# Will this change to a Trainium2 kernel pass its check?

The kernel runs 3 model parts in a row (wan, longf, mobilellm) on the 8 cores of one Trainium2 chip. It is written with Tile and Bass and kept as a source tree under src/, which a build step joins into one file. The check builds it, runs it in the instruction-level simulator with the race detector on, and compares the outputs with a reference. The source before the change passes.

## The change

~~~diff
--- a/src/common/order.py
+++ b/src/common/order.py
@@ -5,10 +5,12 @@
 def chain(*stages):
     for s in stages:
         yield from s
-def first(n, stage):
-    for _ in range(n):
-        next(stage, None)
-        yield
+def play(*steps):
+    for stage, n in steps:
+        if n is None:
+            drain(stage)
+        for _ in range(n or 0):
+            next(stage, None)
 def along(main, *lanes):
     owed = [0.0] * len(lanes)
     for step, _ in enumerate(main):
--- a/src/common/residual.py
+++ b/src/common/residual.py
@@ -1,20 +1,22 @@
 LAG = 3
 def share_and_add(ctx, name, part_buf, recv_buf, chunks, product, finish, ahead, add):
-    net, lines, sent = ctx.net, ctx.net.pair_lines(chunks), []
+    net, lines, sent, late = ctx.net, ctx.net.pair_lines(chunks), [], None
+    def send(c, ps):
+        part, recv = ctx.arena.next(part_buf), ctx.arena.next(recv_buf)
+        finish(c, part, ps)
+        sent.append((recv, net.swap(f"{name}.{c}", recv, part, lines[c])))
+        ahead(c, part)
     def join(c):
         recv, t = sent[c]
         net.land(t, ctx.nc.vector)
         add(c, recv)
         net.retire(f"{name}.{c}", ctx.nc.vector)
-    for c in range(chunks):
-        part, recv = ctx.arena.next(part_buf), ctx.arena.next(recv_buf)
-        finish(c, part, product(c))
-        sent.append((recv, net.swap(f"{name}.{c}", recv, part, lines[c])))
-        ahead(c, part)
-        if c >= LAG:
-            join(c - LAG)
-        yield
-    for c in range(max(0, chunks - LAG), chunks):
-        join(c)
+    for c in range(chunks + 1 + LAG):
+        ps = product(c) if c < chunks else None
+        if late is not None:
+            send(c - 1, late)
+        late = ps
+        if c > LAG:
+            join(c - LAG - 1)
         yield
 
--- a/src/wan/attention.py
+++ b/src/wan/attention.py
@@ -27,7 +27,10 @@
         if j == 0:
             out[g] = ctx.banks.take(AV, (128, 4, 128), F32)
         accumulate(nc, out[g][:, j, :], [(v[:, 128 * i:128 * i + 128], pT[u][:, b, :]) for b, v in enumerate(values)])
+    def keep(u):
+        t, i = divmod(u, HEADS)
         if i in (3, 5):
-            nc.vector.tensor_add(mix[t][:, 4 * g:4 * g + j + 1, :], out[g][:, 0:j + 1, :], wide(vec.col("b_v", 4 * g, j + 1), 128))
-    yield from pipeline(2 * HEADS, (0, scores), (1, weights), (2, turn), (3, sums))
+            g, n = i // 4, i % 4 + 1
+            nc.vector.tensor_add(mix[t][:, 4 * g:4 * g + n, :], out[g][:, 0:n, :], wide(vec.col("b_v", 4 * g, n), 128))
+    yield from pipeline(2 * HEADS, (0, scores), (1, weights), (2, turn), (4, keep), (3, sums))
 
--- a/src/wan/cross.py
+++ b/src/wan/cross.py
@@ -4,26 +4,35 @@
 from src.common.tables import LN_EXP
 from src.common.types import ACT, ALU, AXIS, F32
 from src.common.vectors import wide
-from src.wan.config import KT
-from src.wan.proj import query_scale, row_sums
+from src.wan.config import HEADS, KT
+from src.wan.proj import query_scale
 S, TR, AV, ACC = (4, 5, 6, 7), (3,), (2,), (0, 1)
 def queries(ctx, t, xb, cq, stat, stat_in):
     nc, a, vec = ctx.nc, ctx.arena, ctx.vecs["wan"]
-    sq = a.next("csq")
-    for g, n in ((0, 4), (1, 2)):
-        ps = ctx.banks.take(ACC, (128, n, 128), F32)
+    sq, ps = a.next("csq"), {}
+    def products(g, n):
+        ps[g] = ctx.banks.take(ACC, (128, n, 128), F32)
         for j in range(n):
             i = 4 * g + j
             w = ctx.stream.get(f"w_cq.{i // 3}", shape=(12, 384))
             at = 128 * (i % 3)
-            accumulate(nc, ps[:, j, :], [(w[:, k, at:at + 128], xb[:, k, :]) for k in range(KT)])
-            if j == 1 and g == 0:
-                yield
+            accumulate(nc, ps[g][:, j, :], [(w[:, k, at:at + 128], xb[:, k, :]) for k in range(KT)])
+    def keep(g, n):
         rows = slice(4 * g, 4 * g + n)
-        nc.vector.tensor_add(cq[:, rows, :], ps[:], wide(vec.col("b_cq", 4 * g, n), 128))
+        nc.vector.tensor_add(cq[:, rows, :], ps[g][:], wide(vec.col("b_cq", 4 * g, n), 128))
         nc.scalar.activation(sq[:, rows, :], cq[:, rows, :], ACT.Square)
-        yield
-    ctx.sums[t] = row_sums(ctx, ACC, f"cq{t}", sq, stat, stat_in, [slice(0, 128)])
+    products(0, 4)
+    yield
+    products(1, 2)
+    keep(0, 4)
+    yield
+    keep(1, 2)
+    yield
+    ps = ctx.banks.take(ACC, (128, 1), F32)
+    accumulate(nc, ps[:], [(sq[:, i, :], ctx.consts.ones[:, 0:1]) for i in range(HEADS)])
+    yield
+    nc.vector.tensor_copy(stat[:], ps[:])
+    ctx.sums[t] = ctx.net.swap(f"cq{t}", stat_in, stat)
     yield
 def attend(ctx, t, cq, stat, stat_in, rc, mix):
     nc, a, vec = ctx.nc, ctx.arena, ctx.vecs["wan"]
@@ -32,9 +41,12 @@
         ps[u], st[u] = ctx.banks.take(S, (128, 2, 256), F32), a.next("st")
         for j in range(2):
             nc.tensor.matmul(ps[u][:, j, :], cq[:, 2 * u + j, :], ck[:, 2 * u + j, :], start=True, stop=True)
+    yield
+    for u in range(3):
         nc.vector.tensor_reduce(st[u][:, 0:2], ps[u][:], axis=AXIS.X, op=ALU.max, negate=True)
     yield
     query_scale(ctx, f"cq{t}", ctx.sums[t], stat, stat_in, rc)
+    yield
     def weights(u):
         p[u] = a.next("p")
         nc.vector.tensor_scalar(st[u][:, 2:4], st[u][:, 0:2], rc[:], None, op0=ALU.mult)
@@ -55,8 +67,9 @@
         for j in range(2):
             i = 2 * u + j
             accumulate(nc, out[g][:, i - 4 * g, :], [(cv[:, b, 128 * i:128 * i + 128], pT[u][:, 2 * j + b, :]) for b in range(2)])
+    def keep(u):
         if u:
-            n = 4 if u == 1 else 2
+            g, n = u // 2, 4 if u == 1 else 2
             nc.vector.tensor_add(mix[:, 4 * g:4 * g + n, :], out[g][:, 0:n, :], wide(vec.col("b_cv", 4 * g, n), 128))
-    yield from pipeline(3, (0, weights), (1, turn), (2, sums))
+    yield from pipeline(3, (0, weights), (1, turn), (3, keep), (2, sums))
 
--- a/src/wan/ffn.py
+++ b/src/wan/ffn.py
@@ -13,8 +13,8 @@
     h = a["h2T"]
     ps = ctx.banks.take((3,), (128, 128), F32)
     column_sums(ctx, ps[:], [xb[:, k, :] for k in range(KT)])
+    yield
     nc.scalar.mul(mean[:], ps[:], 1.0 / D)
-    yield
     for c in range(3):
         rows = slice(4 * c, 4 * c + 4)
         nc.vector.tensor_sub(cen[:, rows, :], res[:, rows, :], mean[:].unsqueeze(1).broadcast_to([128, 4, 128]))
@@ -22,6 +22,7 @@
     yield
     ps = ctx.banks.take((3,), (128, 128), F32)
     column_sums(ctx, ps[:], [sq[:, k, :] for k in range(KT)])
+    yield
     rsqrt(ctx, rstd[:], ps[:], D, EPS)
     yield
     for c in range(3):
@@ -29,7 +30,7 @@
         nc.vector.tensor_mul(cen[:, rows, :], cen[:, rows, :], rstd[:].unsqueeze(1).broadcast_to([128, 4, 128]))
         for k in range(4 * c, 4 * c + 4):
             nc.vector.tensor_scalar(h[:, t, k, :], cen[:, k, :], a["mod_plus"][:, 1, k:k + 1], mod(ctx, 3, k), op0=ALU.mult, op1=ALU.add)
-    yield
+        yield
 def up(ctx, tiles, t=None):
     nc, vec, hid, h = ctx.nc, ctx.vecs["wan"], ctx.arena["hid"], ctx.arena["h2T"]
     for m in tiles:
--- a/src/wan/layer.py
+++ b/src/wan/layer.py
@@ -1,4 +1,4 @@
-from src.common.order import along, chain, drain
+from src.common.order import drain, play
 from src.wan import attention, cross, ffn, ln1, mod, proj, reduce, source, start
 from src.wan.config import HEADS, T
 from src.wan.proj import TURN
@@ -8,8 +8,9 @@
     ctx.stream.ahead(3)
     start.source_vectors(ctx)
     start.vectors(ctx)
+    ctx.stream.ahead(4)
     start.memory_rows(ctx)
-    ctx.stream.ahead(6)
+    ctx.stream.ahead(3)
     start.more_vectors(ctx)
     fetch_more()
     ctx.consts.cast()
@@ -27,8 +28,6 @@
     sent = mod.post(ctx)
     start.products(ctx)
     start.source_products(ctx)
-    drain(start.memory(ctx), source.project(ctx))
-    ctx.source_sent = source.send(ctx)
     start.rotary(ctx)
     ln1.residual(ctx, 1, res[1])
     mod.land(ctx, sent)
@@ -67,6 +66,10 @@
     ctx.q_sums = proj.row_sums(ctx, TURN, "q", sq, a["qstat"], a["qstat_in"], [slice(0, 128), slice(128, 256)])
     ctx.arrivals = [*ctx.net.forward(ctx.k_sent), *ctx.net.forward(ctx.v_sent)]
     yield
+def source_positions(ctx):
+    yield from start.memory(ctx)
+    yield from source.project(ctx)
+    ctx.source_sent = source.send(ctx)
 def before_attention(ctx, res):
     proj.query_scale(ctx, "q", ctx.q_sums, ctx.arena["qstat"], ctx.arena["qstat_in"], ctx.arena["rq"])
     ctx.vecs["wan"].turn(TURN)
@@ -80,30 +83,32 @@
     a, net, nc = ctx.arena, ctx.net, ctx.nc
     ctx.k_in, ctx.v_in, ctx.sums = [a.next("k_in") for _ in range(3)], [a.next("v_in") for _ in range(3)], {}
     res = begin(ctx, fetch_more)
-    k = keys(ctx)
-    for _ in range(HEADS + 2):
-        next(k)
-    drain(along(values(ctx), (k, 0, 1)), queries(ctx))
-    drain(before_attention(ctx, res), prepare)
-    ctx.stream.hold(net, ctx.arrivals[-1])
+    k, v, pieces = keys(ctx), values(ctx), before_attention(ctx, res)
+    play((k, HEADS + 2), (v, 2), (k, None), (v, None), (queries(ctx), None), (source_positions(ctx), None), (pieces, None), (prepare, None))
     for t in ctx.arrivals:
         net.land(t, nc.tensor)
     k_tiles = [a["k_own"], *ctx.k_in]
     v_rows = [v[:, t, :] for v in (a["v_own"], *ctx.v_in) for t in range(2)]
     mix, xb, cq, stat, stat_in, rc = ([a.next(n) for _ in range(2)] for n in ("mixT", "xb", "cqT", "cstat", "cstat_in", "rc"))
+    look = attention.attend(ctx, k_tiles, v_rows, mix)
     out = [reduce.attention_out(ctx, t, "w_o", mix[t], res[t], xb[t], 2, "in_o") for t in range(2)]
     query = [cross.queries(ctx, t, xb[t], cq[t], stat[t], stat_in[t]) for t in range(2)]
-    drain(along(attention.attend(ctx, k_tiles, v_rows, mix), (out[0], 9, 1)))
+    play((look, 10), (out[0], 1), (look, 1), (out[0], 1), (look, 1), (out[0], 1), (look, 1), (out[0], 1), (look, 1),
+         (out[0], 1), (look, 1), (out[0], 1), (look, None), (out[0], 1), (query[0], 1))
     for name in ("k_near", "k_far", "k_hop", "v_near", "v_far", "v_hop"):
         net.retire(name, nc.tensor)
     mix2, xb2 = [a.next("mixT") for _ in range(2)], [a.next("xb") for _ in range(2)]
     seek = [cross.attend(ctx, t, cq[t], stat[t], stat_in[t], rc[t], mix2[t]) for t in range(2)]
     out2 = [reduce.attention_out(ctx, t, "w_co", mix2[t], res[t], xb2[t], None, "in_co") for t in range(2)]
-    drain(query[0], along(seek[0], (chain(reduce.add_bias(ctx, res[0], 2), out[1]), 0, 1)))
-    drain(along(out2[0], (chain(query[1], reduce.add_bias(ctx, res[1], 2)), 2, 1)))
-    drain(along(seek[1], (ffn.norm(ctx, 0, res[0], xb2[0]), 0, 1)))
-    drain(along(out2[1], (ffn.up(ctx, range(0, 9), 0), 2, 1.5)))
-    drain(along(ffn.norm(ctx, 1, res[1], xb2[1]), (reduce.add_bias(ctx, res[0], 1), 0, 1)), ffn.up(ctx, range(0, 9), 1),
-          reduce.add_bias(ctx, res[1], 1), ffn.up(ctx, range(9, 18)))
+    norm = [ffn.norm(ctx, t, res[t], xb2[t]) for t in range(2)]
+    play((query[0], 1), (out[1], 1), (query[0], 2), (out[1], 1), (query[0], 1), (out[1], 1), (seek[0], 1), (out[1], 1), (seek[0], 3),
+         (out[1], 1), (seek[0], 1), (out[1], 1), (seek[0], 1), (out[1], 1), (query[1], 1), (seek[0], 1), (query[1], 2), (seek[0], 1),
+         (reduce.add_bias(ctx, res[0], 2), None), (out2[0], 1), (query[1], 1), (out2[0], 1), (query[1], 1), (out2[0], 1), (seek[1], 1), (out2[0], 1),
+         (seek[1], 3), (out2[0], 1), (seek[1], 1), (out2[0], 1), (seek[1], 1), (out2[0], 1), (norm[0], 1), (seek[1], 1), (norm[0], 1),
+         (seek[1], 1), (reduce.add_bias(ctx, res[1], 2), None), (out2[1], 1), (norm[0], 2), (out2[1], 1), (norm[0], 1), (out2[1], 1), (norm[0], 1), (out2[1], 1),
+         (norm[0], 1))
+    up = [ffn.up(ctx, range(18), t) for t in range(2)]
+    play((up[0], 3), (out2[1], 1), (up[0], 1), (out2[1], 1), (up[0], 1), (out2[1], 1), (norm[1], 1), (up[0], 1), (norm[1], 1),
+         (reduce.add_bias(ctx, res[0], 1), None), (up[0], 1), (norm[1], 1), (up[0], 1), (norm[1], None), (up[0], None), (reduce.add_bias(ctx, res[1], 1), None), (up[1], None))
     drain(ffn.down(ctx, res, half_done))
 
--- a/src/wan/plan.py
+++ b/src/wan/plan.py
@@ -10,23 +10,23 @@
         Buf("b_vrows", (16, 128), BF16, s, s), Buf("b_vcols", (128, 16), F32, s, s),
         Buf("e_vrows", (24, 128), BF16, s, "w_mod"), Buf("e_vcols", (128, 24), F32, s, "w_q"),
         Buf("w_vrows", (96, 128), BF16, s, "w_mem"), Buf("w_vcols", (128, 96), F32, s, "w_down"),
-        Buf("s_vrows", (8, 128), BF16, s, "w_mod"), Buf("s_vcols", (128, 8), F32, s, "w_mod"),
-        Buf("bg", (128, 12), F32, s, "w_q"), Buf("gg", (128, 2), F32, s, "w_mod"), Buf("bg_source", (128, 2), F32, s, "w_mod"),
+        Buf("s_vrows", (8, 128), BF16, s, "w_mod"), Buf("s_vcols", (128, 8), F32, s, "w_mem"),
+        Buf("bg", (128, 12), F32, s, "w_q"), Buf("gg", (128, 2), F32, s, "w_mem"), Buf("bg_source", (128, 2), F32, s, "w_mem"),
         Buf("mod_own", (128, 9), F32, s, "w_mod"), Buf("mod_rows", (9, 128), F32, s, "w_mod"),
         Buf("mods_rows", (72, 128), F32, s, "w_mod"), Buf("mods", (128, 72), F32, s, "w_down"),
         Buf("mod_plus", (128, 2, KT), F32, s, "w_up"), Buf("mod_bias", (128, 3, KT), F32, s, "w_down"),
         Buf("x_rows", (128, 2, 1536), BF16, s, "w_mod"), Buf("n_rows", (128, 2, 1536), BF16, s, "w_mod"),
         Buf("bn", (128, 2, 3, 6), F32, s, s), Buf("mv", (128, 2, 2), F32, s, s),
         Buf("nT", (128, 2, KT, 128), BF16, s, "w_mod"),
-        Buf("mem_rows", (128, 2, 1536), BF16, s, "w_mod"), Buf("memT", (128, KT, MEM), BF16, s, "w_mod"),
-        Buf("ck_part", (128, 2, MEM), BF16, s, "w_q"), Buf("cv_part", (128, 2, 192), BF16, s, "w_q"),
-        Buf("ck_sq", (128, 2, MEM), BF16, s, "w_mod"), Buf("ck_sum", (1, MEM), F32, s, "w_q"), Buf("ck_sums", (8, MEM), F32, s, "w_mem"),
+        Buf("mem_rows", (128, 2, 1536), BF16, s, "w_mem"), Buf("memT", (128, KT, MEM), BF16, "w_q", "w_mem"),
+        Buf("ck_part", (128, 2, MEM), BF16, "w_mem", "w_mem"), Buf("cv_part", (128, 2, 192), BF16, "w_mem", "w_mem"),
+        Buf("ck_sq", (128, 2, MEM), BF16, "w_mem", "w_mem"), Buf("ck_sum", (1, MEM), F32, "w_mem", "w_mem"), Buf("ck_sums", (8, MEM), F32, s, "w_mem"),
         Buf("xres", (128, KT, 128), F32, s, "w_down", copies=2),
         Buf("hT", (128, 2, KT, 128), BF16, "w_mod", "w_q"),
         Buf("cs_rows", (128, 2, 2, 64), BF16, s, "w_mod"), Buf("cs_twice", (128, 2, 2, 128), BF16, s, "w_mod"),
         Buf("cosT", (128, T), F32, s, "w_q"), Buf("sinT", (128, T), F32, s, "w_q"),
-        Buf("xg", (128, 2, T), BF16, "w_kv", "w_mem", copies=3), Buf("sq", (128, 6, T), BF16, "w_kv", "w_mem", copies=2),
-        Buf("t1", (128, 2, T), F32, "w_kv", "w_mem", copies=2), Buf("t3", (128, 2, T), F32, "w_kv", "w_mem", copies=3),
+        Buf("xg", (128, 2, T), BF16, "w_kv", "w_q", copies=2), Buf("sq", (128, 6, T), BF16, "w_kv", "w_q"),
+        Buf("t1", (128, 2, T), F32, "w_kv", "w_q", copies=2), Buf("t3", (128, 2, T), F32, "w_kv", "w_kv", copies=3),
         Buf("kstat", (128, T), F32, "w_kv", "w_q"), Buf("kstat_in", (128, T), F32, s, "w_kv"),
         Buf("rk", (128, T), F32, "w_kv", "w_mem", copies=2),
         Buf("qstat", (128, 2), F32, s, "w_down"), Buf("qstat_in", (128, 2), F32, s, "w_down"), Buf("rq", (128, 2), F32, s, "w_down"),
@@ -60,11 +60,11 @@
         out.append(Load(f"{w}.{c}", ((0, 128, (12, n)), None, tall(ins["wan_" + w], slice(384 * c, 384 * c + n)))))
     for c in range(3):
         tall12("w_mod", c)
-    out.append(Load("w_ckv", ((0, 128, (12, 192)), None, tall(ins["wan_w_ck"], slice(0, 192))),
-                    ((12 * 192, 128, (12, 192)), None, tall(ins["wan_w_cv"], slice(0, 192)))))
     for w in ("w_k", "w_v", "w_q"):
         for c in range(2):
             tall12(w, c)
+    out.append(Load("w_ckv", ((0, 128, (12, 192)), None, tall(ins["wan_w_ck"], slice(0, 192))),
+                    ((12 * 192, 128, (12, 192)), None, tall(ins["wan_w_cv"], slice(0, 192)))))
     for w in ("w_o", "w_cq", "w_co"):
         for c in range(2):
             if w == "w_cq":
~~~

## Review

The diff replaces along and most calls of drain in src/wan/layer.py by play lists, whose entries hold a step count or None, and moves memory, source.project and source.send behind queries. In what order did the old layer issue those stages?

~~~text
$ cat -n src/wan/layer.py | sed -n '1,80p'
1	from src.common.order import along, chain, drain
2	from src.wan import attention, cross, ffn, ln1, mod, proj, reduce, source, start
3	from src.wan.config import HEADS, T
4	from src.wan.proj import TURN
5	def begin(ctx, fetch_more):
6	    a = ctx.arena
7	    start.inputs(ctx)
8	    ctx.stream.ahead(3)
9	    start.source_vectors(ctx)
10	    start.vectors(ctx)
11	    start.memory_rows(ctx)
12	    ctx.stream.ahead(6)
13	    start.more_vectors(ctx)
14	    fetch_more()
15	    ctx.consts.cast()
16	    mod.activate(ctx)
17	    for t in range(2):
18	        ln1.stats(ctx, t)
19	    mod.condition(ctx)
20	    part = mod.own_part(ctx)
21	    for t in range(2):
22	        ln1.normalize(ctx, t)
23	        next(part)
24	    res = [a.next("xres") for _ in range(2)]
25	    ln1.residual(ctx, 0, res[0])
26	    drain(part)
27	    sent = mod.post(ctx)
28	    start.products(ctx)
29	    start.source_products(ctx)
30	    drain(start.memory(ctx), source.project(ctx))
31	    ctx.source_sent = source.send(ctx)
32	    start.rotary(ctx)
33	    ln1.residual(ctx, 1, res[1])
34	    mod.land(ctx, sent)
35	    ln1.modulate(ctx)
36	    return res
37	def keys(ctx):
38	    a, nc, vec = ctx.arena, ctx.nc, ctx.vecs["early"]
39	    sq, sums = a.next("sq"), []
40	    def done(j, xg):
41	        t3 = a.next("t3")
42	        proj.rope(ctx, xg, lambda t1, t2: nc.vector.tensor_add(t3[:], t1[:], t2[:]))
43	        sums.append(t3)
44	    yield from proj.heads(ctx, "w_k", lambda k: a["hT"][:, :, k, :], lambda i: vec.col("g_kn", i), lambda i: a["bg"][:, 6 + i:7 + i],
45	                          lambda i: vec.col("b_k", i), sq, done)
46	    t = proj.post_key_sums(ctx, "kstat", sq, "kstat", "kstat_in")
47	    yield
48	    rk = a.next("rk")
49	    proj.key_scale(ctx, "kstat", t, "kstat", "kstat_in", rk)
50	    wide = rk[:].unsqueeze(1).broadcast_to([128, 2, T])
51	    for j in range(3):
52	        nc.vector.tensor_mul(a["k_own"][:, 2 * j:2 * j + 2, :], sums[j][:], wide)
53	    ctx.k_sent = ctx.net.gather("k", *ctx.k_in, a["k_own"])
54	    yield
55	def values(ctx):
56	    a = ctx.arena
57	    yield from proj.values(ctx, "w_v", lambda t, k: a["hT"][:, t, k, :], a["v_own"])
58	    ctx.v_sent = ctx.net.gather("v", *ctx.v_in, a["v_own"])
59	    yield
60	def queries(ctx):
61	    a, nc, vec = ctx.arena, ctx.nc, ctx.vecs["early"]
62	    sq = a.next("sq")
63	    def done(j, xg):
64	        proj.rope(ctx, xg, lambda t1, t2: nc.vector.tensor_add(a["qT"][:, 2 * j:2 * j + 2, :], t1[:], t2[:]))
65	    yield from proj.heads(ctx, "w_q", lambda k: a["hT"][:, :, k, :], lambda i: vec.col("g_qn", i), lambda i: a["bg"][:, i:i + 1],
66	                          lambda i: vec.col("b_q", i), sq, done)
67	    ctx.q_sums = proj.row_sums(ctx, TURN, "q", sq, a["qstat"], a["qstat_in"], [slice(0, 128), slice(128, 256)])
68	    ctx.arrivals = [*ctx.net.forward(ctx.k_sent), *ctx.net.forward(ctx.v_sent)]
69	    yield
70	def before_attention(ctx, res):
71	    proj.query_scale(ctx, "q", ctx.q_sums, ctx.arena["qstat"], ctx.arena["qstat_in"], ctx.arena["rq"])
72	    ctx.vecs["wan"].turn(TURN)
73	    yield
74	    yield from source.finish(ctx, ctx.source_sent)
75	    ctx.net.retire("source", ctx.nc.vector)
76	    mod.biases(ctx)
77	    for r in res:
78	        yield from reduce.add_bias(ctx, r, 0)
79	def run(ctx, fetch_more, prepare, half_done):
80	    a, net, nc = ctx.arena, ctx.net, ctx.nc
~~~

The old begin drained start.memory and source.project, then ran source.send, before keys (lines 30-31); the new code runs them after queries. The diff also shortens lifetimes in src/wan/plan.py for xg, sq, t1, t3 and ck_part, and moves that of memT to w_q and w_mem. What phases do these lifetimes name?

~~~text
$ cat -n src/wan/plan.py | sed -n '1,80p'
1	from src.common.arena import Buf
2	from src.common.stream import Load, tall
3	from src.common.types import BF16, F32
4	from src.wan.config import FF_OWN, KT, MEM, T, UP_TILES
5	STAGES = ["w_start", "w_mod", "w_kv", "w_q", "w_mem", "w_att", "w_cross", "w_ln2", "w_up", "w_down", "w_out"]
6	def bufs():
7	    s = "w_start"
8	    return [
9	        Buf("cond_rows", (12, 128), BF16, s, s), Buf("condT", (128, 12), BF16, s, s),
10	        Buf("b_vrows", (16, 128), BF16, s, s), Buf("b_vcols", (128, 16), F32, s, s),
11	        Buf("e_vrows", (24, 128), BF16, s, "w_mod"), Buf("e_vcols", (128, 24), F32, s, "w_q"),
12	        Buf("w_vrows", (96, 128), BF16, s, "w_mem"), Buf("w_vcols", (128, 96), F32, s, "w_down"),
13	        Buf("s_vrows", (8, 128), BF16, s, "w_mod"), Buf("s_vcols", (128, 8), F32, s, "w_mod"),
14	        Buf("bg", (128, 12), F32, s, "w_q"), Buf("gg", (128, 2), F32, s, "w_mod"), Buf("bg_source", (128, 2), F32, s, "w_mod"),
15	        Buf("mod_own", (128, 9), F32, s, "w_mod"), Buf("mod_rows", (9, 128), F32, s, "w_mod"),
16	        Buf("mods_rows", (72, 128), F32, s, "w_mod"), Buf("mods", (128, 72), F32, s, "w_down"),
17	        Buf("mod_plus", (128, 2, KT), F32, s, "w_up"), Buf("mod_bias", (128, 3, KT), F32, s, "w_down"),
18	        Buf("x_rows", (128, 2, 1536), BF16, s, "w_mod"), Buf("n_rows", (128, 2, 1536), BF16, s, "w_mod"),
19	        Buf("bn", (128, 2, 3, 6), F32, s, s), Buf("mv", (128, 2, 2), F32, s, s),
20	        Buf("nT", (128, 2, KT, 128), BF16, s, "w_mod"),
21	        Buf("mem_rows", (128, 2, 1536), BF16, s, "w_mod"), Buf("memT", (128, KT, MEM), BF16, s, "w_mod"),
22	        Buf("ck_part", (128, 2, MEM), BF16, s, "w_q"), Buf("cv_part", (128, 2, 192), BF16, s, "w_q"),
23	        Buf("ck_sq", (128, 2, MEM), BF16, s, "w_mod"), Buf("ck_sum", (1, MEM), F32, s, "w_q"), Buf("ck_sums", (8, MEM), F32, s, "w_mem"),
24	        Buf("xres", (128, KT, 128), F32, s, "w_down", copies=2),
25	        Buf("hT", (128, 2, KT, 128), BF16, "w_mod", "w_q"),
26	        Buf("cs_rows", (128, 2, 2, 64), BF16, s, "w_mod"), Buf("cs_twice", (128, 2, 2, 128), BF16, s, "w_mod"),
27	        Buf("cosT", (128, T), F32, s, "w_q"), Buf("sinT", (128, T), F32, s, "w_q"),
28	        Buf("xg", (128, 2, T), BF16, "w_kv", "w_mem", copies=3), Buf("sq", (128, 6, T), BF16, "w_kv", "w_mem", copies=2),
29	        Buf("t1", (128, 2, T), F32, "w_kv", "w_mem", copies=2), Buf("t3", (128, 2, T), F32, "w_kv", "w_mem", copies=3),
30	        Buf("kstat", (128, T), F32, "w_kv", "w_q"), Buf("kstat_in", (128, T), F32, s, "w_kv"),
31	        Buf("rk", (128, T), F32, "w_kv", "w_mem", copies=2),
32	        Buf("qstat", (128, 2), F32, s, "w_down"), Buf("qstat_in", (128, 2), F32, s, "w_down"), Buf("rq", (128, 2), F32, s, "w_down"),
33	        Buf("ck", (128, 6, MEM), BF16, s, "w_ln2"), Buf("cv", (128, 2, 768), BF16, s, "w_ln2"),
34	        Buf("k_own", (128, 6, T), BF16, "w_kv", "w_att"), Buf("k_in", (128, 6, T), BF16, s, "w_att", copies=3),
35	        Buf("v_own", (128, 2, 768), BF16, "w_kv", "w_att"), Buf("v_in", (128, 2, 768), BF16, s, "w_att", copies=3),
36	        Buf("qT", (128, 6, T), BF16, "w_q", "w_att"),
37	        Buf("p", (128, 1024), BF16, "w_att", "w_ln2", copies=3),
38	        Buf("pT", (128, 8, 128), BF16, "w_att", "w_ln2", copies=2),
39	        Buf("st", (128, 8), F32, s, "w_down", copies=6),
40	        Buf("mixT", (128, 6, 128), BF16, "w_att", "w_up", copies=2),
41	        Buf("xa", (128, 4, 128), F32, "w_att", "w_up", copies=3),
42	        Buf("xb", (128, KT, 128), BF16, "w_att", "w_up", copies=2),
43	        Buf("part", (128, 4, 128), BF16, "w_att", "w_down", copies=6),
44	        Buf("in_o", (128, 4, 128), BF16, "w_q", "w_cross", copies=6),
45	        Buf("in_co", (128, 4, 128), BF16, "w_att", "w_up", copies=6),
46	        Buf("in_down", (128, 4, 128), BF16, "w_ln2", "w_down", copies=6),
47	        Buf("cqT", (128, 6, 128), BF16, "w_att", "w_ln2", copies=2), Buf("csq", (128, 6, 128), BF16, "w_att", "w_cross", copies=1),
48	        Buf("cstat", (128, 1), F32, s, "w_down", copies=2), Buf("cstat_in", (128, 1), F32, s, "w_down", copies=2),
49	        Buf("rc", (128, 1), F32, s, "w_down", copies=2),
50	        Buf("mean", (128, 128), F32, "w_ln2", "w_up", copies=2), Buf("rstd", (128, 128), F32, "w_ln2", "w_up", copies=2),
51	        Buf("cen", (128, KT, 128), BF16, "w_ln2", "w_up", copies=2), Buf("sq2", (128, KT, 128), BF16, "w_ln2", "w_up", copies=2),
52	        Buf("h2T", (128, 2, KT, 128), BF16, "w_ln2", "w_up"),
53	        Buf("hid", (128, UP_TILES, T), BF16, "w_up", "w_down"),
54	        Buf("x3T", (128, KT, T), BF16, "w_down", "w_out"), Buf("x3b", (128, 8, 6, 32), BF16, "w_down", "l_qkv"),
55	        Buf("y_rows", (128, 2, 1536), BF16, "w_out", "m_out"),
56	    ]
57	def loads(ins):
58	    out = []
59	    def tall12(w, c, n=384):
60	        out.append(Load(f"{w}.{c}", ((0, 128, (12, n)), None, tall(ins["wan_" + w], slice(384 * c, 384 * c + n)))))
61	    for c in range(3):
62	        tall12("w_mod", c)
63	    out.append(Load("w_ckv", ((0, 128, (12, 192)), None, tall(ins["wan_w_ck"], slice(0, 192))),
64	                    ((12 * 192, 128, (12, 192)), None, tall(ins["wan_w_cv"], slice(0, 192)))))
65	    for w in ("w_k", "w_v", "w_q"):
66	        for c in range(2):
67	            tall12(w, c)
68	    for w in ("w_o", "w_cq", "w_co"):
69	        for c in range(2):
70	            if w == "w_cq":
71	                tall12(w, c)
72	            else:
73	                out.append(Load(f"{w}.{c}", ((0, 128, (6, 768)), None, tall(ins["wan_" + w], slice(768 * c, 768 * c + 768)))))
74	    for c in range(6):
75	        tall12("w_up", c, min(384, FF_OWN - 384 * c))
76	    down = ins["wan_w_down"]
77	    for c in range(6):
78	        cols = slice(256 * c, 256 * c + 256)
79	        out.append(Load(f"w_down.{c}", ((0, 128, (17, 256)), None, tall(down[0:17 * 128, :], cols)),
80	                        ((17 * 256, 64, (256,)), None, down[17 * 128:FF_OWN, cols])))
~~~

The stages run w_start, w_mod, w_kv, w_q, w_mem, w_att; sq falls to one copy, xg to two, mixT and xb have two copies each. What do next and copies in src/common/arena.py do with a reused copy, and how are phase overlaps placed and ordered?

~~~text
$ cat -n src/common/arena.py | sed -n '1,80p'
1	from dataclasses import dataclass
2	from concourse import bass, mybir
3	BANK = 2048
4	LIMIT = 212_800
5	@dataclass(frozen=True)
6	class Buf:
7	    name: str
8	    shape: tuple
9	    dtype: object
10	    first: str
11	    last: str
12	    copies: int = 1
13	    @property
14	    def slot_bytes(self):
15	        n = 1
16	        for d in self.shape[1:]:
17	            n *= d
18	        return -(-n * mybir.dt.size(self.dtype) // 32) * 32
19	    @property
20	    def bytes(self):
21	        return self.slot_bytes * self.copies
22	def place(bufs, stages):
23	    at = {s: i for i, s in enumerate(stages)}
24	    span = {b.name: (at[b.first], at[b.last]) for b in bufs}
25	    placed = {}
26	    for b in sorted(bufs, key=lambda b: -b.bytes * (1 + span[b.name][1] - span[b.name][0])):
27	        lo, hi = span[b.name]
28	        assert lo <= hi, b.name
29	        taken = sorted((placed[o.name], placed[o.name] + o.bytes) for o in bufs
30	                       if o.name in placed and span[o.name][0] <= hi and lo <= span[o.name][1])
31	        off = 0
32	        for a, z in taken:
33	            if off + b.bytes <= a:
34	                break
35	            off = max(off, z)
36	        assert off + b.bytes <= LIMIT, f"SBUF plan: no room for {b.name}"
37	        placed[b.name] = off
38	    return placed
39	class Arena:
40	    def __init__(self, pool, bufs, stages):
41	        self.pool, self.bufs = pool, {b.name: b for b in bufs}
42	        assert len(self.bufs) == len(bufs), "two buffers of one name"
43	        self.offsets, self.made, self.turn = place(bufs, stages), {}, {}
44	    def __getitem__(self, name):
45	        if name not in self.made:
46	            self.made[name] = self.next(name)
47	        return self.made[name]
48	    def next(self, name):
49	        b = self.bufs[name]
50	        turn = self.turn[name] = self.turn.get(name, -1) + 1
51	        off = self.offsets[name] + b.slot_bytes * (turn % b.copies)
52	        return self.pool.tile(list(b.shape), b.dtype, name=f"{name}_{turn}", offset=off)
53	class Banks:
54	    def __init__(self, pool):
55	        self.pool, self.turn, self.count = pool, {}, 0
56	    def take(self, ring, shape, dtype):
57	        turn = self.turn[ring] = self.turn.get(ring, -1) + 1
58	        self.count += 1
59	        bank = ring[turn % len(ring)]
60	        return self.pool.tile(list(shape), dtype, name=f"ps{self.count}", offset=bank * BANK)
~~~

A copy or a bank is taken by a pool.tile call with a fixed offset at lines 48-52 and 56-60, so its order rests on the pool. What does lib say of a tile placed on an offset that an older tile holds?

~~~text
$ grep -rnE '(offset.*(overlap|release|older|stale|slot|alias))|((overlap|release).*offset)|released? (tile|when|after|by)|use.after.release|manual.*offset|stale' lib/concourse
(library or docs, not printed)
~~~

Those lines of lib did not show what the pool does with an offset still held. The diff puts keep with the larger lag ahead of sums in pipeline, and adds play beside it in src/common/order.py. How many steps does pipeline run, and does the first or the last stage set the count?

~~~text
$ cat -n src/common/order.py | sed -n '1,40p'
1	def drain(*stages):
2	    for s in stages:
3	        for _ in s:
4	            pass
5	def chain(*stages):
6	    for s in stages:
7	        yield from s
8	def first(n, stage):
9	    for _ in range(n):
10	        next(stage, None)
11	        yield
12	def along(main, *lanes):
13	    owed = [0.0] * len(lanes)
14	    for step, _ in enumerate(main):
15	        for n, (stage, first, rate) in enumerate(lanes):
16	            if step >= first:
17	                owed[n] += rate
18	            while owed[n] >= 1.0:
19	                owed[n] -= 1.0
20	                next(stage, None)
21	        yield
22	    for stage, _, _ in lanes:
23	        yield from stage
24	def pipeline(n, *steps):
25	    for i in range(n + max(skew for skew, _ in steps)):
26	        for skew, work in steps:
27	            if 0 <= i - skew < n:
28	                work(i - skew)
29	        yield
~~~

The diff also splits cross.queries and cross.attend in src/wan/cross.py into more yields around banks S, AV and ACC, and the play counts in run rest on them. Which tiles and banks does each step take?

~~~text
$ cat -n src/wan/cross.py | sed -n '1,65p'
1	from src.common.matmul import accumulate
2	from src.common.order import pipeline
3	from src.common.softmax import flip
4	from src.common.tables import LN_EXP
5	from src.common.types import ACT, ALU, AXIS, F32
6	from src.common.vectors import wide
7	from src.wan.config import KT
8	from src.wan.proj import query_scale, row_sums
9	S, TR, AV, ACC = (4, 5, 6, 7), (3,), (2,), (0, 1)
10	def queries(ctx, t, xb, cq, stat, stat_in):
11	    nc, a, vec = ctx.nc, ctx.arena, ctx.vecs["wan"]
12	    sq = a.next("csq")
13	    for g, n in ((0, 4), (1, 2)):
14	        ps = ctx.banks.take(ACC, (128, n, 128), F32)
15	        for j in range(n):
16	            i = 4 * g + j
17	            w = ctx.stream.get(f"w_cq.{i // 3}", shape=(12, 384))
18	            at = 128 * (i % 3)
19	            accumulate(nc, ps[:, j, :], [(w[:, k, at:at + 128], xb[:, k, :]) for k in range(KT)])
20	            if j == 1 and g == 0:
21	                yield
22	        rows = slice(4 * g, 4 * g + n)
23	        nc.vector.tensor_add(cq[:, rows, :], ps[:], wide(vec.col("b_cq", 4 * g, n), 128))
24	        nc.scalar.activation(sq[:, rows, :], cq[:, rows, :], ACT.Square)
25	        yield
26	    ctx.sums[t] = row_sums(ctx, ACC, f"cq{t}", sq, stat, stat_in, [slice(0, 128)])
27	    yield
28	def attend(ctx, t, cq, stat, stat_in, rc, mix):
29	    nc, a, vec = ctx.nc, ctx.arena, ctx.vecs["wan"]
30	    ck, cv, ps, p, pT, st, out = a["ck"], a["cv"], {}, {}, {}, {}, {}
31	    for u in range(3):
32	        ps[u], st[u] = ctx.banks.take(S, (128, 2, 256), F32), a.next("st")
33	        for j in range(2):
34	            nc.tensor.matmul(ps[u][:, j, :], cq[:, 2 * u + j, :], ck[:, 2 * u + j, :], start=True, stop=True)
35	        nc.vector.tensor_reduce(st[u][:, 0:2], ps[u][:], axis=AXIS.X, op=ALU.max, negate=True)
36	    yield
37	    query_scale(ctx, f"cq{t}", ctx.sums[t], stat, stat_in, rc)
38	    def weights(u):
39	        p[u] = a.next("p")
40	        nc.vector.tensor_scalar(st[u][:, 2:4], st[u][:, 0:2], rc[:], None, op0=ALU.mult)
41	        ctx.tables.use(LN_EXP)
42	        for j in range(2):
43	            nc.scalar.activation(p[u][:, 256 * j:256 * j + 256], ps[u][:, j, :], ACT.Exp, bias=st[u][:, 2 + j:3 + j], scale=rc[:], accum_out=st[u][:, 4 + j:5 + j])
44	    def turn(u):
45	        nc.vector.reciprocal(st[u][:, 6:8], st[u][:, 4:6])
46	        for j in range(2):
47	            part = p[u][:, 256 * j:256 * j + 256]
48	            nc.vector.tensor_scalar(part, part, st[u][:, 6 + j:7 + j], None, op0=ALU.mult)
49	        pT[u] = a.next("pT")
50	        flip(ctx, TR, p[u][:, 0:512], [(128 * b, 128) for b in range(4)], pT[u][:, 0:4, :], nc.vector.tensor_copy)
51	    def sums(u):
52	        g = u // 2
53	        if u != 1:
54	            out[g] = ctx.banks.take(AV, (128, 4, 128), F32)
55	        for j in range(2):
56	            i = 2 * u + j
57	            accumulate(nc, out[g][:, i - 4 * g, :], [(cv[:, b, 128 * i:128 * i + 128], pT[u][:, 2 * j + b, :]) for b in range(2)])
58	        if u:
59	            n = 4 if u == 1 else 2
60	            nc.vector.tensor_add(mix[:, 4 * g:4 * g + n, :], out[g][:, 0:n, :], wide(vec.col("b_cv", 4 * g, n), 128))
61	    yield from pipeline(3, (0, weights), (1, turn), (2, sums))
~~~

In src/common/order.py lines 24-29 the largest skew sets the steps, and keep, with the larger skew, gets its turn after sums. The diff runs ffn.up over range(18) for tile 0 and then tile 1, drops stream.hold, moves w_ckv behind w_q and alters ahead. How many loads does src/common/stream.py keep?

~~~text
$ cat -n src/common/stream.py | sed -n '1,80p'
1	from src.common.arena import Buf
2	from src.common.types import BF16
3	SLOT = 4608
4	SLOTS = 10
5	def ring_buf(stages):
6	    return Buf("ring", (128, SLOT), BF16, stages[0], stages[-1], copies=SLOTS)
7	class Load:
8	    def __init__(self, name, *parts):
9	        self.name, self.parts = name, parts
10	    def issue(self, tc, slot, sem):
11	        with tc.tile_critical(done={(sem, 16 * len(self.parts)): [slot]}):
12	            for where, cols, src in self.parts:
13	                dst = view(slot, *where)
14	                tc.nc.sync.dma_start(out=dst if cols is None else dst[:, :, cols], in_=src).then_inc(sem, 16)
15	class Stream:
16	    def __init__(self, tc, arena, loads):
17	        self.tc, self.arena, self.loads = tc, arena, list(loads)
18	        self.issued, self.slots = 0, {}
19	        self.sems = [tc.alloc_semaphore(f"ring{i}") for i in range(SLOTS)]
20	    def ahead(self, n=1):
21	        for _ in range(min(n, len(self.loads) - self.issued)):
22	            load, slot = self.loads[self.issued], self.arena.next("ring")
23	            load.issue(self.tc, slot, self.sems[self.issued % SLOTS])
24	            self.issued += 1
25	            self.slots[load.name] = slot
26	    def hold(self, net, t):
27	        here = net.local("held")
28	        with self.tc.tile_critical(done={(here, 1): []}):
29	            self.tc.nc.sync.wait_ge(t.line.recv, t.arrive)
30	            self.tc.nc.sync.nop().then_inc(here, 1)
31	    def get(self, name, off=0, parts=128, shape=None):
32	        while name not in self.slots:
33	            self.ahead()
34	        return view(self.slots[name], off, parts, shape)
35	def view(slot, off, parts, shape):
36	    n = 1
37	    for d in shape:
38	        n *= d
39	    assert off + n <= SLOT, (off, shape)
40	    flat = slot[0:parts, off:off + n]
41	    return flat if len(shape) == 1 else flat.rearrange("p (a b) -> p a b", a=shape[0])
42	def tall(src, cols):
43	    return src.rearrange("(k p) n -> p k n", p=128)[:, :, cols]
~~~

In src/common/stream.py a slot passes on after ten loads (lines 21-25). Ring reuse, mixT and csq reuse, banks, and step counts are open. New cross.attend yields three times, then pipeline(3) with skew 3 runs 3+3=6 steps, so nine in all, while play gives seek[0] 1+3+1+1+1+1=8. What does product in src/wan/reduce.py read of mix2?

~~~text
$ cat -n src/wan/reduce.py | sed -n '1,50p'
1	from src.common.matmul import accumulate
2	from src.common.residual import share_and_add
3	from src.common.types import F32
4	from src.common.vectors import wide
5	from src.wan.mod import mod
6	ACC = (0, 1)
7	def attention_out(ctx, t, weight, mix, res, xb, scale, recv):
8	    nc, xa = ctx.nc, {}
9	    def product(c):
10	        ps = ctx.banks.take(ACC, (128, 4, 128), F32)
11	        for j in range(4):
12	            m = 4 * c + j
13	            w, at = ctx.stream.get(f"{weight}.{m // 6}", shape=(6, 768)), 128 * (m % 6)
14	            accumulate(nc, ps[:, j, :], [(w[:, i, at:at + 128], mix[:, i, :]) for i in range(6)])
15	        return ps
16	    def finish(c, part, ps):
17	        if scale is None:
18	            nc.scalar.copy(part[:], ps[:])
19	        else:
20	            nc.vector.tensor_mul(part[:], ps[:], wide(mod(ctx, scale, 4 * c, 4), 128))
21	    def ahead(c, part):
22	        xa[c] = ctx.arena.next("xa")
23	        nc.gpsimd.tensor_add(xa[c][:], res[:, 4 * c:4 * c + 4, :], part[:])
24	    def add(c, got):
25	        nc.vector.tensor_add(xb[:, 4 * c:4 * c + 4, :], xa[c][:], got[:])
26	        nc.gpsimd.tensor_add(res[:, 4 * c:4 * c + 4, :], xa[c][:], got[:])
27	    yield from share_and_add(ctx, f"{weight}{t}", "part", recv, 3, product, finish, ahead, add)
28	def add_bias(ctx, res, row):
29	    nc, bias = ctx.nc, ctx.arena["mod_bias"]
30	    for c in range(3):
31	        rows = res[:, 4 * c:4 * c + 4, :]
32	        nc.gpsimd.tensor_add(rows, rows, wide(bias[:, row, 4 * c:4 * c + 4], 128))
33	    yield
~~~

Lines 9-14 of src/wan/reduce.py show product reading all six rows of mix. With eight of nine seek[0] steps, keep(2), the writer of mix2 rows 4 and 5, is not reached before out2[0]. What do the libraries say of a tile read whose bytes were never written: refused, reported by the simulator, or silent?

~~~text
$ grep -rnE '[Uu]ninit|[Uu]nwritten|never written|before (it is |being )?written|not (been )?written|poison' lib/concourse
(library or docs, not printed)
~~~

The result points to check_uninitialized_reads in lib/concourse/timeline_sim.py line 176 and poisoned memory in lib/concourse/bass_interp.py, without showing the case of memory an earlier tile wrote. What do the pages in docs say of reads of unwritten or reused tile bytes, of old tiles and of release at an explicit offset?

~~~text
$ grep -rnE '[Uu]ninit|[Uu]nwritten|never written|poison|[Ss]tale|older tile|old tile|offset=|previous tile|releas' docs
(library or docs, not printed)
~~~

Lines 48-61 of docs/trainium-docs/programming-models/02-tile.md speak of tiles placed with offset=, and by line 48 the first write of such a tile waits for the last use of tiles that were written there before. What happens by those lines when an older tile is read after a newer one is written, as in the ACC banks, and when bytes of a tile are read unwritten?

~~~text
$ cat -n docs/trainium-docs/programming-models/02-tile.md | sed -n '46,66p'
(library or docs, not printed)
~~~

Line 48 of that page makes the first write on held bytes wait for the older tile's last use, covering ACC bank and mixT overlap; unwritten bytes it does not settle. Does the simulator or Tile track initialised bytes of a tile, and clear that state when another tile takes them, so that mix2 rows 4-5 would be reported?

~~~text
$ grep -rnE 'uninitiali[sz]ed|mark_(un)?init|(un)?initialized.*(tile|bytes|read)|reads?.*(another|different) (tile|tensor)|garbage.*(tile|read)|shadow' lib/concourse
(library or docs, not printed)
~~~

The result shows ShadowMemory in tile_rust.pyi, a shadow argument in race_detector.pyi and mark_initialized_by_host in bass_interp.py; it does not show how a replaced tile is marked, so a reported bad read is likely rather than proved. src/common/exchange.py, source and proj, attention's head and other ahead calls are unread, and open. Does the check report the read of mix2 rows 4 and 5?

## Verdict

1. The change defers the write of out into mix in cross.attend to keep with skew 3, and replaces along and most calls of drain by play lists, many of whose entries hold fixed counts.
2. Before: pipeline(3) with largest skew 2 ran 5 steps, sums itself wrote mix, and drain ran seek to its end before out2.
3. Now: three yields, then order.py:25 gives 3+3=6 steps, so nine. The play list gives seek[0] 1+3+1+1+1+1=8 and seek[1] 1+3+1+1+1+1=8. The eighth is i=4: keep(1) and sums(2). keep(2), at i=5, is not reached, so it never writes rows 4 and 5 of mix2.
4. reduce.py:14 multiplies mix[:, i, :] for i in range(6), so out2 reads those two rows unwritten. mixT has two copies (plan.py:40), so the bytes are those of the earlier mix tile. This weighs most: a bad read; plain wrong values is the less likely outcome.
5. ACC banks: product(1) of out[1] takes the bank of product(0) before finish reads it, since query[0] took the other between. By line 48 of Tile's page the first write of a tile placed with offset= waits for the last use of tiles that were written there before, and no cycle is seen in the lines read.
6. Ring: w_up.0 is load 16 and goes at load 26, so ten slots suffice unless other ahead calls exist; open.
7. Moved source stage, net semaphores and lifetimes: not read in full, open, and of lower weight.

Forecast: bad read.

## The check

~~~text
tile_stack_wan_longf_mobilellm.py: 52 modules, 1804 lines
E   concourse.bass_interp.WorkerFailure: Worker process crashed during simulation: 1 (exit code 1), 2 (exit code 1), 3 (exit code 1), 4 (exit code 1), 5 (exit code 1), 6 (exit code 1)
E   Worker 1 raised RuntimeError: Attempt to read data for sbuf tensor mixT_2_9517 (id: 175) accessed memory that's potentially conflicting with
E     - mixT_0_8101 (debug: Some(OpDebugInfo(OpDebugInfoData { op_name: None, tensorizer_id: None, filename: Some("tile_stack_wan_longf_mobilellm.py"), lineno: Some(55), bass_funcname: Some("common_arena__Arena.next"), kernel_name: Some("test_tile_stack_wan_longf_mobilellm:timed_kernel"), 
E    [len(self.mem_ids) = 402]
E   caused by RuntimeError: in instruction I-10917: OpDebugInfo(OpDebugInfoData { op_name: None, tensorizer_id: None, filename: Some("tile_stack_wan_longf_mobilellm.py"), lineno: Some(353), bass_funcname: Some("common_matmul__accumulate"), kernel_name: Some("test_tile_stack_wan_longf_mobilellm:timed_kernel"), 
E   (The other workers' errors are in this exception's `raised`, and on stderr.)
1 failed
~~~

## Finding the cause

The check reports a read of mixT_2 that meets bytes of mixT_0, in accumulate, as forecast: the unwritten rows of mix2[0]. The changed src/wan/layer.py holds the play lists. Do the step counts printed there stop seek[0] and seek[1] at eight, and where would the ninth step belong?

~~~text
$ cat -n src/wan/layer.py | sed -n '82,116p'
82	def run(ctx, fetch_more, prepare, half_done):
83	    a, net, nc = ctx.arena, ctx.net, ctx.nc
84	    ctx.k_in, ctx.v_in, ctx.sums = [a.next("k_in") for _ in range(3)], [a.next("v_in") for _ in range(3)], {}
85	    res = begin(ctx, fetch_more)
86	    k, v, pieces = keys(ctx), values(ctx), before_attention(ctx, res)
87	    play((k, HEADS + 2), (v, 2), (k, None), (v, None), (queries(ctx), None), (source_positions(ctx), None), (pieces, None), (prepare, None))
88	    for t in ctx.arrivals:
89	        net.land(t, nc.tensor)
90	    k_tiles = [a["k_own"], *ctx.k_in]
91	    v_rows = [v[:, t, :] for v in (a["v_own"], *ctx.v_in) for t in range(2)]
92	    mix, xb, cq, stat, stat_in, rc = ([a.next(n) for _ in range(2)] for n in ("mixT", "xb", "cqT", "cstat", "cstat_in", "rc"))
93	    look = attention.attend(ctx, k_tiles, v_rows, mix)
94	    out = [reduce.attention_out(ctx, t, "w_o", mix[t], res[t], xb[t], 2, "in_o") for t in range(2)]
95	    query = [cross.queries(ctx, t, xb[t], cq[t], stat[t], stat_in[t]) for t in range(2)]
96	    play((look, 10), (out[0], 1), (look, 1), (out[0], 1), (look, 1), (out[0], 1), (look, 1), (out[0], 1), (look, 1),
97	         (out[0], 1), (look, 1), (out[0], 1), (look, None), (out[0], 1), (query[0], 1))
98	    for name in ("k_near", "k_far", "k_hop", "v_near", "v_far", "v_hop"):
99	        net.retire(name, nc.tensor)
100	    mix2, xb2 = [a.next("mixT") for _ in range(2)], [a.next("xb") for _ in range(2)]
101	    seek = [cross.attend(ctx, t, cq[t], stat[t], stat_in[t], rc[t], mix2[t]) for t in range(2)]
102	    out2 = [reduce.attention_out(ctx, t, "w_co", mix2[t], res[t], xb2[t], None, "in_co") for t in range(2)]
103	    norm = [ffn.norm(ctx, t, res[t], xb2[t]) for t in range(2)]
104	    play((query[0], 1), (out[1], 1), (query[0], 2), (out[1], 1), (query[0], 1), (out[1], 1), (seek[0], 1), (out[1], 1), (seek[0], 3),
105	         (out[1], 1), (seek[0], 1), (out[1], 1), (seek[0], 1), (out[1], 1), (query[1], 1), (seek[0], 1), (query[1], 2), (seek[0], 1),
106	         (reduce.add_bias(ctx, res[0], 2), None), (out2[0], 1), (query[1], 1), (out2[0], 1), (query[1], 1), (out2[0], 1), (seek[1], 1), (out2[0], 1),
107	         (seek[1], 3), (out2[0], 1), (seek[1], 1), (out2[0], 1), (seek[1], 1), (out2[0], 1), (norm[0], 1), (seek[1], 1), (norm[0], 1),
108	         (seek[1], 1), (reduce.add_bias(ctx, res[1], 2), None), (out2[1], 1), (norm[0], 2), (out2[1], 1), (norm[0], 1), (out2[1], 1), (norm[0], 1), (out2[1], 1),
109	         (norm[0], 1))
110	    up = [ffn.up(ctx, range(18), t) for t in range(2)]
111	    play((up[0], 3), (out2[1], 1), (up[0], 1), (out2[1], 1), (up[0], 1), (out2[1], 1), (norm[1], 1), (up[0], 1), (norm[1], 1),
112	         (reduce.add_bias(ctx, res[0], 1), None), (up[0], 1), (norm[1], 1), (up[0], 1), (norm[1], None), (up[0], None), (reduce.add_bias(ctx, res[1], 1), None), (up[1], None))
113	    drain(ffn.down(ctx, res, half_done))
~~~

The cross attention steps must be counted in the changed source too, since the diff shows them in pieces. Which yields and which skews does attend in src/wan/cross.py now have, and which step writes rows 4 and 5 of mix?

~~~text
$ cat -n src/wan/cross.py | sed -n '36,76p'
36	    yield
37	def attend(ctx, t, cq, stat, stat_in, rc, mix):
38	    nc, a, vec = ctx.nc, ctx.arena, ctx.vecs["wan"]
39	    ck, cv, ps, p, pT, st, out = a["ck"], a["cv"], {}, {}, {}, {}, {}
40	    for u in range(3):
41	        ps[u], st[u] = ctx.banks.take(S, (128, 2, 256), F32), a.next("st")
42	        for j in range(2):
43	            nc.tensor.matmul(ps[u][:, j, :], cq[:, 2 * u + j, :], ck[:, 2 * u + j, :], start=True, stop=True)
44	    yield
45	    for u in range(3):
46	        nc.vector.tensor_reduce(st[u][:, 0:2], ps[u][:], axis=AXIS.X, op=ALU.max, negate=True)
47	    yield
48	    query_scale(ctx, f"cq{t}", ctx.sums[t], stat, stat_in, rc)
49	    yield
50	    def weights(u):
51	        p[u] = a.next("p")
52	        nc.vector.tensor_scalar(st[u][:, 2:4], st[u][:, 0:2], rc[:], None, op0=ALU.mult)
53	        ctx.tables.use(LN_EXP)
54	        for j in range(2):
55	            nc.scalar.activation(p[u][:, 256 * j:256 * j + 256], ps[u][:, j, :], ACT.Exp, bias=st[u][:, 2 + j:3 + j], scale=rc[:], accum_out=st[u][:, 4 + j:5 + j])
56	    def turn(u):
57	        nc.vector.reciprocal(st[u][:, 6:8], st[u][:, 4:6])
58	        for j in range(2):
59	            part = p[u][:, 256 * j:256 * j + 256]
60	            nc.vector.tensor_scalar(part, part, st[u][:, 6 + j:7 + j], None, op0=ALU.mult)
61	        pT[u] = a.next("pT")
62	        flip(ctx, TR, p[u][:, 0:512], [(128 * b, 128) for b in range(4)], pT[u][:, 0:4, :], nc.vector.tensor_copy)
63	    def sums(u):
64	        g = u // 2
65	        if u != 1:
66	            out[g] = ctx.banks.take(AV, (128, 4, 128), F32)
67	        for j in range(2):
68	            i = 2 * u + j
69	            accumulate(nc, out[g][:, i - 4 * g, :], [(cv[:, b, 128 * i:128 * i + 128], pT[u][:, 2 * j + b, :]) for b in range(2)])
70	    def keep(u):
71	        if u:
72	            g, n = u // 2, 4 if u == 1 else 2
73	            nc.vector.tensor_add(mix[:, 4 * g:4 * g + n, :], out[g][:, 0:n, :], wide(vec.col("b_cv", 4 * g, n), 128))
74	    yield from pipeline(3, (0, weights), (1, turn), (3, keep), (2, sums))
~~~

The play lists also count attention.attend as look, ten steps before the first out[0] step. Does src/wan/attention.py yield ahead of its pipeline, and does keep(5), the last writer of mix[0], fall inside those ten steps?

~~~text
$ cat -n src/wan/attention.py | sed -n '1,40p'
1	from src.common.matmul import accumulate
2	from src.common.order import pipeline
3	from src.common.softmax import divide, exponents, flip
4	from src.common.types import F32
5	from src.common.vectors import wide
6	from src.wan.config import HEADS, T
7	S, TR, AV = (4, 6), (3,), (2,)
8	def attend(ctx, keys, values, mix):
9	    nc, a, vec = ctx.nc, ctx.arena, ctx.vecs["wan"]
10	    q, rq, ps, p, pT, st, out = a["qT"], a["rq"], {}, {}, {}, {}, {}
11	    def scores(u):
12	        t, i = divmod(u, HEADS)
13	        ps[u] = ctx.banks.take(S, (128, 1024), F32)
14	        for b, k in enumerate(keys):
15	            nc.tensor.matmul(ps[u][:, T * b:T * b + T], q[:, i, 128 * t:128 * t + 128], k[:, i, :], start=True, stop=True)
16	    def weights(u):
17	        t = u // HEADS
18	        p[u], st[u] = a.next("p"), a.next("st")
19	        exponents(ctx, ps[u][:], p[u][:], st[u], rq[:, t:t + 1])
20	    def turn(u):
21	        divide(ctx, p[u][:], st[u])
22	        pT[u] = a.next("pT")
23	        flip(ctx, TR, p[u][:], [(128 * b, 128) for b in range(8)], pT[u][:], nc.vector.tensor_copy if u % 3 == 2 else nc.scalar.copy)
24	    def sums(u):
25	        t, i = divmod(u, HEADS)
26	        g, j = divmod(i, 4)
27	        if j == 0:
28	            out[g] = ctx.banks.take(AV, (128, 4, 128), F32)
29	        accumulate(nc, out[g][:, j, :], [(v[:, 128 * i:128 * i + 128], pT[u][:, b, :]) for b, v in enumerate(values)])
30	    def keep(u):
31	        t, i = divmod(u, HEADS)
32	        if i in (3, 5):
33	            g, n = i // 4, i % 4 + 1
34	            nc.vector.tensor_add(mix[t][:, 4 * g:4 * g + n, :], out[g][:, 0:n, :], wide(vec.col("b_v", 4 * g, n), 128))
35	    yield from pipeline(2 * HEADS, (0, scores), (1, weights), (2, turn), (4, keep), (3, sums))
~~~

src/wan/cross.py lines 44, 47 and 49 yield three times and line 74 adds six steps, so keep(2) is step nine; play stops at eight in lines 104-108. In src/wan/attention.py keep(5) falls at i=9, the tenth look step, as line 96 counts. Does draining seek at its last entry in each list cure the read?

The message names a read of mixT_2 in accumulate that meets bytes of mixT_0. mixT_2 is mix2[0] (layer.py line 100), on the first of two mixT copies. In cross.py attend yields at lines 44, 47 and 49, and pipeline(3) with largest skew 3 gives 3+3=6 more steps, nine in all; keep(2), which writes rows 4 and 5, comes in the ninth. The play list of layer.py lines 104-105 gives seek[0] 1+3+1+1+1+1=8 steps, and lines 106-108 give seek[1] eight as well. out2[0] starts at line 106, and product in reduce.py line 14 reads all six rows. Moving the tensor_add from sums at skew 2 to keep at skew 3 added the step that the play counts lack.

~~~diff
--- a/src/wan/layer.py
+++ b/src/wan/layer.py
@@ -102,10 +102,10 @@
     out2 = [reduce.attention_out(ctx, t, "w_co", mix2[t], res[t], xb2[t], None, "in_co") for t in range(2)]
     norm = [ffn.norm(ctx, t, res[t], xb2[t]) for t in range(2)]
     play((query[0], 1), (out[1], 1), (query[0], 2), (out[1], 1), (query[0], 1), (out[1], 1), (seek[0], 1), (out[1], 1), (seek[0], 3),
-         (out[1], 1), (seek[0], 1), (out[1], 1), (seek[0], 1), (out[1], 1), (query[1], 1), (seek[0], 1), (query[1], 2), (seek[0], 1),
+         (out[1], 1), (seek[0], 1), (out[1], 1), (seek[0], 1), (out[1], 1), (query[1], 1), (seek[0], 1), (query[1], 2), (seek[0], None),
          (reduce.add_bias(ctx, res[0], 2), None), (out2[0], 1), (query[1], 1), (out2[0], 1), (query[1], 1), (out2[0], 1), (seek[1], 1), (out2[0], 1),
          (seek[1], 3), (out2[0], 1), (seek[1], 1), (out2[0], 1), (seek[1], 1), (out2[0], 1), (norm[0], 1), (seek[1], 1), (norm[0], 1),
-         (seek[1], 1), (reduce.add_bias(ctx, res[1], 2), None), (out2[1], 1), (norm[0], 2), (out2[1], 1), (norm[0], 1), (out2[1], 1), (norm[0], 1), (out2[1], 1),
+         (seek[1], None), (reduce.add_bias(ctx, res[1], 2), None), (out2[1], 1), (norm[0], 2), (out2[1], 1), (norm[0], 1), (out2[1], 1), (norm[0], 1), (out2[1], 1),
          (norm[0], 1))
     up = [ffn.up(ctx, range(18), t) for t in range(2)]
     play((up[0], 3), (out2[1], 1), (up[0], 1), (out2[1], 1), (up[0], 1), (out2[1], 1), (norm[1], 1), (up[0], 1), (norm[1], 1),
~~~

Both seek stages now reach step nine, so keep(2) writes rows 4 and 5 of each mix2 tile before out2 reads them. The read of mixT_2 should no longer be reported, and the check likely passes, since the other counts in these play lists match their stages.

~~~text
tile_stack_wan_longf_mobilellm.py: 52 modules, 1804 lines
Relative error of output 0 in the simulator: 2.441e-03
Relative error of output 1 in the simulator: 4.992e-03
Relative error of output 2 in the simulator: 5.871e-03
1 passed
~~~

The fix was run again with one part left out at a time (lines of the changed kernel):
- src/wan/layer.py:105: needed; without it: E   concourse.bass_interp.WorkerFailure: Worker process crashed during simulation: 1 (exit code 1), 2 (exit code 1), 5 (exit code 1), 6 (exit code 1), 7 (exit code 1), 8 (exit code 1)
- src/wan/layer.py:108: needed; without it: E   concourse.bass_interp.WorkerFailure: Worker process crashed during simulation: 1 (exit code 1), 2 (exit code 1), 3 (exit code 1), 4 (exit code 1), 5 (exit code 1), 6 (exit code 1), 7 (exit code 1)

## Why

In src/wan/cross.py the changed attend yields three times and then runs pipeline(3) with largest skew 3, which makes nine steps. The ninth holds keep(2), the writer of rows 4 and 5 of mix. The play list in src/wan/layer.py gave seek[0] and seek[1] eight steps each, while product in src/wan/reduce.py reads all six rows. The failing run reported a read of mixT_2, which is mix2[0], in accumulate as potentially conflicting with mixT_0. With both seeks run to their end the check passed; leaving out either edit crashed workers again, though those printed lines name no tensor.

In the source before the change and in the version that passed, each seek ran to its end before the out2 that reads its mix2 tile; the version that stopped both seeks one step short failed.

Read before the verdict: src/wan/layer.py:1-80, src/wan/plan.py:1-80, src/common/arena.py:1-80, src/common/order.py:1-40, src/wan/cross.py:1-65, src/common/stream.py:1-80, src/wan/reduce.py:1-50, docs/trainium-docs/programming-models/02-tile.md:46-66.
